# Will this change to a Trainium2 kernel pass its check?

The kernel runs 3 model parts in a row (falcon3, mt5d, qwen306) on the 8 cores of one Trainium2 chip. It is written with Tile and Bass and kept as a source tree under src/, which a build step joins into one file. The check builds it, runs it in the instruction-level simulator with the race detector on, and compares the outputs with a reference. The source before the change passes.

## The change

~~~diff
--- a/src/falcon3/wo.py
+++ b/src/falcon3/wo.py
@@ -47,5 +47,5 @@
 def send_squares(k):
     k.x.gather(k.f.ssq_all[:], k.f.ssq[:], "R p f -> S (R p) f")
 def send_residual(k):
-    k.x.scatter(k.f.x1_own[:], k.f.x1b[:], "R p S f -> S p R f", block=True)
+    k.x.scatter(k.f.x1_own[:], k.f.x1b[:], "R p S f -> S p R f")
 
--- a/src/mt5d/plan.py
+++ b/src/mt5d/plan.py
@@ -1,21 +1,21 @@
 from src.common.arena import BF16, F32
-from src.common.stages import F_ATT, F_DOWN, F_DOWN2, F_FFN, F_FFN2, F_FRONT, M_CO, M_CROSS, M_FFN, M_MID, M_OUT, M_QKV, M_SELF, Q_ATT, Q_QKV
+from src.common.stages import F_DOWN2, F_FFN, F_FFN2, M_CO, M_CROSS, M_FFN, M_MID, M_OUT, M_QKV, M_SELF, Q_ATT, Q_QKV
 class Plan:
     def __init__(self, a):
         self.w_in = {}
         D = a.region("D")
-        self.mem = D.take("m_mem", [128, 2, 768], BF16, (F_FRONT, F_ATT))
-        self.memT = D.take("m_memT", [128, 6, 160], BF16, (F_FRONT, F_ATT))
-        self.wck = D.take("m_wck", [128, 6, 384], BF16, (F_FRONT, F_ATT))
-        self.wcv = D.take("m_wcv", [128, 6, 384], BF16, (F_FRONT, F_ATT))
+        self.mem = D.take("m_mem", [128, 2, 768], BF16, (F_FFN, M_QKV))
+        self.memT = D.take("m_memT", [128, 6, 160], BF16, (F_FFN, M_QKV))
+        self.wck = D.take("m_wck", [128, 6, 384], BF16, (F_FFN, M_QKV))
+        self.wcv = D.take("m_wcv", [128, 6, 384], BF16, (F_FFN, M_QKV))
         X = a.region("X")
-        self.ck = X.take("m_ck", [128, 3, 160], BF16, (F_ATT, F_DOWN))
-        self.cv = X.take("m_cv", [128, 384], BF16, (F_ATT, F_DOWN))
-        self.cv2 = X.take("m_cv2", [32, 384], BF16, (F_ATT, F_DOWN))
-        D = a.region("D")
-        self.ck_all = D.take("m_ck_all", [128, 8, 480], BF16, (F_FFN, M_CROSS))
-        self.cv_all = D.take("m_cv_all", [128, 8, 384], BF16, (F_FFN, M_CROSS))
-        self.cv_tail = D.take("m_cv_tail", [128, 768], BF16, (F_FFN, M_CROSS))
+        self.ck = X.take("m_ck", [128, 3, 160], BF16, (M_QKV, M_SELF))
+        self.cv = X.take("m_cv", [128, 384], BF16, (M_QKV, M_SELF))
+        self.cv2 = X.take("m_cv2", [32, 384], BF16, (M_QKV, M_SELF))
+        C = a.region("C")
+        self.ck_all = C.take("m_ck_all", [128, 8, 480], BF16, (M_SELF, M_CROSS))
+        self.cv_all = C.take("m_cv_all", [128, 8, 384], BF16, (M_SELF, M_CROSS))
+        self.cv_tail = C.take("m_cv_tail", [128, 768], BF16, (M_SELF, M_CROSS))
         A = a.region("A")
         for n, last in (("wq", M_QKV), ("wk", M_QKV), ("wv", M_QKV), ("wo", M_MID), ("wcq", M_MID)):
             setattr(self, n, A.take("m_" + n, [128, 6, 768], BF16, (F_FFN, last)))
--- a/src/mt5d/qkv.py
+++ b/src/mt5d/qkv.py
@@ -40,7 +40,7 @@
     p = k.m
     k.x.gather(p.k_all[:], p.k[:].rearrange("p i n -> p (i n)"), "R p f -> S p R f")
     for u in range(2):
-        k.x.gather(p.v_all[u][:], p.v[12 * u:12 * u + 12, :], "R p f -> S (R p) f")
+        k.x.gather(p.v_all[u][:], p.v[12 * u:12 * u + 12, :], "R p f -> S (R p) f", block=u == 1)
 def query(k, name, bank, factor=None, sums=None):
     p = k.m
     w = getattr(p, name)
--- a/src/qwen306/plan.py
+++ b/src/qwen306/plan.py
@@ -6,12 +6,12 @@
         B = a.region("B1")
         self.v_past = B.take("q_v_past", [128, 16, 4, 128], BF16, (F_FFN2 + 1, Q_ATT))
         self.k_rows = B.take("q_k_rows", [128, 16, 4, 128], BF16, (F_FFN2 + 1, Q_QKV))
-        C = a.region("C")
-        self.kT = C.take("q_kT", [128, 16, 512], BF16, (M_SELF, Q_ATT))
-        self.gate = C.take("q_gate", [128, 8, 384], BF16, (M_SELF, Q_FFN))
-        self.up = C.take("q_up", [128, 8, 384], BF16, (M_SELF, Q_FFN))
-        self.sum1 = C.take("q_sum1", [128, 8, 128], BF16, (M_CO, Q_OUT))
-        self.sum2 = C.take("q_sum2", [128, 8, 128], BF16, (M_CO, Q_OUT))
+        self.kT = a.region("C", 16).take("q_kT", [128, 16, 512], BF16, (M_SELF, Q_ATT))
+        D = a.region("D")
+        self.gate = D.take("q_gate", [128, 8, 384], BF16, (M_SELF, Q_FFN))
+        self.up = D.take("q_up", [128, 8, 384], BF16, (M_SELF, Q_FFN))
+        self.sum1 = a.region("X").take("q_sum1", [128, 8, 128], BF16, (M_CO, Q_OUT))
+        self.sum2 = a.region("B0", 29.5).take("q_sum2", [128, 8, 128], BF16, (M_CO, Q_OUT))
         A = a.region("A")
         late = (M_SELF, Q_OUT)
         self.wq = A.take("q_wq", [128, 8, 256], BF16, late)
--- a/src/schedule.py
+++ b/src/schedule.py
@@ -23,8 +23,7 @@
         k.c.load_core(k)
         load.qkv(k)
         load.wo(k)
-        m_load.memory(k)
-        load.gate_up(k, 0, "gate")
+        load.gate_up(k, 0)
         k.c.make_rest(k)
         front.run(k, attention.start)
         front.own_x(k)
@@ -36,12 +35,7 @@
         attention.second(k)
     attention.send(k, 1)
     with Section(k):
-        memory.turn(k)
-        warm(k, 4, 4)
-        memory.project(k)
-        k.w.hold(warm(k, 4, 1))
-        load.gate_up(k, 0, "up")
-        warm(k, 4, 9)
+        warm(k, 4, 14)
     for t in range(2):
         with Section(k):
             wo.run(k, t)
@@ -61,6 +55,7 @@
             load.gate_up(k, group)
         load.down(k)
         m_load.first(k, "kvq")
+        m_load.memory(k)
         m_load.second(k)
         ffn.finish(k, lambda: tables(k, SILU))
         down.first(k)
@@ -87,7 +82,9 @@
     memory.send(k)
     with Section(k):
         qkv.query(k, "wq", 4, factor)
-        warm(k, 7, 10)
+        memory.turn(k)
+        warm(k, 4, 2)
+        memory.project(k)
     with Section(k):
         m_attention.run(k)
         out.add_to_x(k, "wo", 7)
~~~

## Review

The diff moves memory.turn and memory.project in src/schedule.py from the section after attention.send(k, 1) to the section of qkv.query "wq", and memory.send stands just above the latter section. In what order do load, turn, project and send stand in the source file before the change?

~~~text
$ cat -n src/schedule.py | sed -n '14,93p'
14	    p = k.f
15	    with Section(k):
16	        tables(k, LN_EXP)
17	        k.rank = k.pe.partition_id()
18	        load.x(k)
19	        k.c.make(k)
20	        load.gain(k)
21	        load.turn_rows(k)
22	        k.c.load(k)
23	        k.c.load_core(k)
24	        load.qkv(k)
25	        load.wo(k)
26	        m_load.memory(k)
27	        load.gate_up(k, 0, "gate")
28	        k.c.make_rest(k)
29	        front.run(k, attention.start)
30	        front.own_x(k)
31	        warm(k, 7, 2)
32	        attention.first(k)
33	        k.section.uses("PVAG", *k.c.all)
34	    attention.send(k, 0)
35	    with Section(k):
36	        attention.second(k)
37	    attention.send(k, 1)
38	    with Section(k):
39	        memory.turn(k)
40	        warm(k, 4, 4)
41	        memory.project(k)
42	        k.w.hold(warm(k, 4, 1))
43	        load.gate_up(k, 0, "up")
44	        warm(k, 4, 9)
45	    for t in range(2):
46	        with Section(k):
47	            wo.run(k, t)
48	        wo.send(k, t)
49	    with Section(k):
50	        wo.squares(k)
51	        wo.residual(k)
52	        k.w.hold(warm(k, 4, 23))
53	        load.gate_up(k, 1)
54	    wo.send_squares(k)
55	    wo.send_residual(k)
56	    with Section(k):
57	        ffn.start(k, 0)
58	    with Section(k):
59	        ffn.start(k, 1)
60	        for group in (2, 3):
61	            load.gate_up(k, group)
62	        load.down(k)
63	        m_load.first(k, "kvq")
64	        m_load.second(k)
65	        ffn.finish(k, lambda: tables(k, SILU))
66	        down.first(k)
67	        down.product(k, (4, 5))
68	    down.send(k, 0)
69	def mt5d(k):
70	    p = k.m
71	    with Section(k):
72	        down.product(k, range(6, 13))
73	        k.w.hold(k.f.tile_in[9])
74	        m_load.third(k)
75	        q_load.keys(k, 0, 2)
76	    with Section(k):
77	        tables(k, LN_EXP)
78	        qkv.begin(k, reduce.add_up(k, 0, 4, k.V))
79	        qkv.mask(k)
80	        down.product(k, (13,))
81	        factor = p.norm.factors(k.bank[5], p.small[0:32, 15:16])
82	        down.product(k, (14, 15))
83	        k.section.uses("VA", p.small)
84	    with Section(k):
85	        qkv.keys_values(k, factor)
86	    qkv.send(k)
87	    memory.send(k)
88	    with Section(k):
89	        qkv.query(k, "wq", 4, factor)
90	        warm(k, 7, 10)
91	    with Section(k):
92	        m_attention.run(k)
93	        out.add_to_x(k, "wo", 7)
~~~

Line 87 of src/schedule.py shows memory.send above the section at 88 to 90 into which the diff puts memory.turn and memory.project, so send would precede project in program order. From these lines and the diff's names: where are turn, project and send defined, and who touches ck, cv, cv2, ck_all, cv_all, cv_tail?

~~~text
$ grep -rnE 'def (turn|project|send|memory|warm|hold)\b|\.(ck|cv|cv2|ck_all|cv_all|cv_tail|memT|wck|wcv|mem)\b' src
src/schedule.py:170:    into = (*f.mix_all, *f.x1_all, f.ssq_all, f.x1_own, *f.part_in, m.k_all, *m.v_all, m.ck_all, m.cv_all, m.h_all, m.part_in, m.next_in, q.sum1, q.sum2)
src/qwen306/ffn.py:10:def send(k, dst, src):
src/qwen306/qkv.py:17:def project(k, sums):
src/qwen306/qkv.py:35:def turn(k, full, v_full):
src/common/warm.py:1:def warm(k, bank, count):
src/common/stream.py:17:    def hold(self, *marks):
src/common/exchange.py:16:    def send(self, dst, src, block, **pattern):
src/mt5d/reduce.py:19:def send(k):
src/mt5d/cross.py:55:    k.section.uses("P", p.q, p.ck_all, p.cv_all, p.cv_tail, *p.cp, *p.cpT, p.mix, k.c.ident)
src/mt5d/plan.py:7:        self.mem = D.take("m_mem", [128, 2, 768], BF16, (F_FRONT, F_ATT))
src/mt5d/plan.py:8:        self.memT = D.take("m_memT", [128, 6, 160], BF16, (F_FRONT, F_ATT))
src/mt5d/plan.py:9:        self.wck = D.take("m_wck", [128, 6, 384], BF16, (F_FRONT, F_ATT))
src/mt5d/plan.py:10:        self.wcv = D.take("m_wcv", [128, 6, 384], BF16, (F_FRONT, F_ATT))
src/mt5d/plan.py:12:        self.ck = X.take("m_ck", [128, 3, 160], BF16, (F_ATT, F_DOWN))
src/mt5d/plan.py:13:        self.cv = X.take("m_cv", [128, 384], BF16, (F_ATT, F_DOWN))
src/mt5d/plan.py:14:        self.cv2 = X.take("m_cv2", [32, 384], BF16, (F_ATT, F_DOWN))
src/mt5d/plan.py:16:        self.ck_all = D.take("m_ck_all", [128, 8, 480], BF16, (F_FFN, M_CROSS))
src/mt5d/plan.py:17:        self.cv_all = D.take("m_cv_all", [128, 8, 384], BF16, (F_FFN, M_CROSS))
src/mt5d/plan.py:18:        self.cv_tail = D.take("m_cv_tail", [128, 768], BF16, (F_FFN, M_CROSS))
src/mt5d/memory.py:3:def turn(k):
src/mt5d/memory.py:10:            full = k.pe.transpose(b[:, n * j:n * j + n], p.mem[0:n, t, pairs(j)], c.ident[0:n, 0:n])
src/mt5d/memory.py:12:        p.memT_in.append(line.up(copy(p.memT[:, :, 128 * t:128 * t + n], b[:, 0:6 * n].rearrange("p (j n) -> p j n", j=6))))
src/mt5d/memory.py:13:    k.section.uses("P", p.mem, p.memT, c.ident)
src/mt5d/memory.py:15:def project(k):
src/mt5d/memory.py:21:            mm = k.pe.matmul(b[:, 160 * m:160 * m + 160], p.wck[:, j, 128 * m:128 * m + 128], p.memT[:, j, :],
src/mt5d/memory.py:25:    k.V.up(k.dve.tensor_copy(p.ck[:], b[:, 0:480].rearrange("p (m n) -> p m n", m=3)))
src/mt5d/memory.py:26:    for t, n, dst, bank in ((0, 128, p.cv, 7), (1, 32, p.cv2, 5)):
src/mt5d/memory.py:29:            mm = k.pe.matmul(b[0:n, 0:384], p.memT[:, j, 128 * t:128 * t + n], p.wcv[:, j, :], start=j == 0, stop=j == 5)
src/mt5d/memory.py:32:    k.section.uses("P", p.wck, p.wcv, p.memT)
src/mt5d/memory.py:33:    k.section.uses("VA", p.ck, p.cv, p.cv2, k.bank[5], k.bank[6], k.bank[7])
src/mt5d/memory.py:34:def send(k):
src/mt5d/memory.py:36:    k.x.gather(p.ck_all[:], p.ck[:].rearrange("p m n -> p (m n)"), "R p f -> S p R f")
src/mt5d/memory.py:37:    k.x.gather(p.cv_all[:], p.cv[:], "R p f -> S p R f")
src/mt5d/memory.py:38:    k.x.gather(k.tail_all[:, :], p.cv2[:], "R p f -> S (R p) f")
src/mt5d/memory.py:41:    k.sp.dma_start(out=p.cv_tail[:].rearrange("p (a f) -> p a f", a=2), in_=k.tail_all[:, :].rearrange("(a p) f -> p a f", a=2))
src/mt5d/memory.py:45:    return k.m.ck_all[64 * i:64 * i + 64, 4 * a:4 * a + 4, 160 * j + lo:160 * j + hi]
src/mt5d/memory.py:48:        return k.m.cv_tail[:, 64 * h:64 * h + 64]
src/mt5d/memory.py:49:    return k.m.cv_all[:, 4 * (h // 6) + tile, 64 * (h % 6):64 * (h % 6) + 64]
src/mt5d/ffn.py:40:def send(k):
src/mt5d/load.py:11:def memory(k):
(49 lines in all)
~~~

The grep puts turn, project and send in src/mt5d/memory.py lines 3, 15 and 34, with send gathering p.ck, p.cv and p.cv2 into ck_all, cv_all and k.tail_all; exchange.send is at src/common/exchange.py:16. From that file: what do turn, project and send emit, in which banks, and does anything in send wait for or postpone behind project?

~~~text
$ cat -n src/mt5d/memory.py | sed -n '1,50p'
1	from src.common.arena import BF16
2	from src.common.tokens import pairs
3	def turn(k):
4	    p, c = k.m, k.c
5	    p.memT_in = []
6	    k.P.wait(*p.w_in["mem"])
7	    for t, n, bank, line, copy in ((0, 128, 7, k.V, k.dve.tensor_copy), (1, 32, 6, k.A, k.act.copy)):
8	        b = k.bank[bank].bitcast(BF16)
9	        for j in range(6):
10	            full = k.pe.transpose(b[:, n * j:n * j + n], p.mem[0:n, t, pairs(j)], c.ident[0:n, 0:n])
11	        line.wait(k.P.up(full))
12	        p.memT_in.append(line.up(copy(p.memT[:, :, 128 * t:128 * t + n], b[:, 0:6 * n].rearrange("p (j n) -> p j n", j=6))))
13	    k.section.uses("P", p.mem, p.memT, c.ident)
14	    k.section.uses("VA", k.bank[6], k.bank[7])
15	def project(k):
16	    p = k.m
17	    k.P.wait(*p.memT_in, *p.w_in["wck"], *p.w_in["wcv"])
18	    b = k.bank[6]
19	    for m in range(3):
20	        for j in range(6):
21	            mm = k.pe.matmul(b[:, 160 * m:160 * m + 160], p.wck[:, j, 128 * m:128 * m + 128], p.memT[:, j, :],
22	                             start=m == 0 and j == 0, stop=j == 5, skip_group_check=True)
23	    p.keys_done = k.P.up(mm)
24	    k.V.wait(p.keys_done)
25	    k.V.up(k.dve.tensor_copy(p.ck[:], b[:, 0:480].rearrange("p (m n) -> p m n", m=3)))
26	    for t, n, dst, bank in ((0, 128, p.cv, 7), (1, 32, p.cv2, 5)):
27	        b = k.bank[bank]
28	        for j in range(6):
29	            mm = k.pe.matmul(b[0:n, 0:384], p.memT[:, j, 128 * t:128 * t + n], p.wcv[:, j, :], start=j == 0, stop=j == 5)
30	        k.A.wait(k.P.up(mm))
31	        k.A.up(k.act.copy(dst[:], b[0:n, 0:384]))
32	    k.section.uses("P", p.wck, p.wcv, p.memT)
33	    k.section.uses("VA", p.ck, p.cv, p.cv2, k.bank[5], k.bank[6], k.bank[7])
34	def send(k):
35	    p = k.m
36	    k.x.gather(p.ck_all[:], p.ck[:].rearrange("p m n -> p (m n)"), "R p f -> S p R f")
37	    k.x.gather(p.cv_all[:], p.cv[:], "R p f -> S p R f")
38	    k.x.gather(k.tail_all[:, :], p.cv2[:], "R p f -> S (R p) f")
39	def tail(k):
40	    p = k.m
41	    k.sp.dma_start(out=p.cv_tail[:].rearrange("p (a f) -> p a f", a=2), in_=k.tail_all[:, :].rearrange("(a p) f -> p a f", a=2))
42	def keys(k, h, lo, hi):
43	    m, i = h // 2, h % 2
44	    a, j = m // 3, m % 3
45	    return k.m.ck_all[64 * i:64 * i + 64, 4 * a:4 * a + 4, 160 * j + lo:160 * j + hi]
46	def values(k, h, tile):
47	    if tile == 4:
48	        return k.m.cv_tail[:, 64 * h:64 * h + 64]
49	    return k.m.cv_all[:, 4 * (h // 6) + tile, 64 * (h % 6):64 * (h % 6) + 64]
~~~

send at src/mt5d/memory.py:34-38 holds three plain x.gather calls with no wait of its own; turn writes banks 6 and 7, project banks 5, 6 and 7. The diff also alters block on gather and scatter. From src/common/exchange.py: what does a gather emit, and where does its block go?

~~~text
$ grep -rnE '.*' src/common/exchange.py
1:from concourse import mybir
2:from concourse.libnrt import ArmIdentity, get_dma_mask_from_physical
3:ARMS = 128
4:def core_of(arm, rank):
5:    first = int(arm) - int(arm) % 8
6:    chip = [ArmIdentity(first + q, n=ARMS) for q in range(8)]
7:    return next(a.pa for a in chip if a.logical % 8 == rank)
8:def route(arm, source, target):
9:    return get_dma_mask_from_physical(core_of(arm, source).phys, core_of(arm, target).phys)
10:class Exchange:
11:    def __init__(self, k, sems, shared):
12:        self.tc = k.tc
13:        self.block = k.tc.collective(replica_groups=[list(range(8))], sems=sems, shared_outs=shared)
14:        self.cc = self.block.__enter__()
15:        self.free = list(self.cc.sems)
16:    def send(self, dst, src, block, **pattern):
17:        sem = self.free.pop(0)
18:        inc = self.cc.remote_dma_broadcast_einops(dst, src, remote_sem=sem, **pattern)
19:        self.cc.wait_inc(sem, inc, acquire=[dst], block_collective=block)
20:    def gather(self, dst, src, pattern, block=False):
21:        self.send(dst, src, block, repeat=pattern)
22:    def scatter(self, dst, src, pattern, block=False):
23:        self.send(dst, src, block, rearrange=pattern)
24:    def to_first(self, dst, slot, src):
25:        sem = self.free.pop(0)
26:        for arm in self.tc.SwitchCoreId([mybir.EngineType.Pool], n=ARMS):
27:            rank, target = arm.logical % 8, core_of(arm, 0)
28:            self.cc.remote_dma(slot(rank), src, remote_sem=sem, pid=target.pnc, routing_id=target.rid,
29:                               dma_engine_mask=route(arm, rank, 0))
30:            if rank == 0:
31:                self.cc.wait_inc(sem, sum(route(arm, r, 0).bit_count() for r in range(8)), acquire=[dst])
32:    def close(self):
33:        self.block.__exit__(None, None, None)
~~~

A gather at src/common/exchange.py:16-21 emits remote_dma_broadcast_einops and then cc.wait_inc with block_collective; those lines do not show when the source is read or whether anything is postponed. From these names: where does the library define collective, remote_dma_broadcast_einops, wait_inc and block_collective?

~~~text
$ grep -rnE 'block_collective|def (collective|remote_dma_broadcast_einops|wait_inc)\b|deferred|pending_(collective|send|wait)' lib/concourse
(library or docs, not printed)
~~~

The grep points to lib/concourse/tile.py: lines 607 to 716 mention the blocking wait, and wait_inc is defined at line 727. The start time of a send is still open. From lib/concourse/tile.py around line 655: what does the blocking wait do that is taken from the residual scatter?

~~~text
$ cat -n lib/concourse/tile.py | sed -n '645,724p'
(library or docs, not printed)
~~~

Open hazards: unwritten ck, cv and cv2; bank 4 shared by query and warm; bank 6 or 7 overwritten by turn; moved tiles overlapping; the lost blocking wait. From the diff's src/mt5d/qkv.py: how does query use bank 4, and what waits guard it?

~~~text
$ cat -n src/mt5d/qkv.py | sed -n '1,66p'
1	from src.common.kernel import ACT, ALU
2	from src.common.products import columns, plain
3	def begin(k, y0):
4	    p = k.m
5	    src = k.f.y0T[:, 0:6, :]
6	    p.norm.begin(src, "mt5d_g_a", y0, p.h)
7	    k.G.wait(y0)
8	    p.x_in = k.G.up(k.pool.tensor_copy(p.x[:], src))
9	    k.section.uses("AVG", k.f.y0T, p.x)
10	def mask(k):
11	    c = k.c
12	    k.dve.tensor_scalar(k.m.mask[:], c.key_at[:], c.core[:, 0:1], -1.0e30, ALU.is_gt, ALU.mult)
13	    k.section.uses("V", k.m.mask, c.key_at, c.core)
14	def factored(k, out, bank, full, factor):
15	    n = out.shape[2]
16	    k.V.wait(full, factor)
17	    b = k.bank[bank][:, 0:192].rearrange("p (i n) -> p i n", i=6)[:, :, 0:n]
18	    return k.V.up(k.dve.tensor_tensor(out, b, k.m.r[:, 0:n].unsqueeze(1).to_broadcast([128, 6, n]), ALU.mult))
19	def keys_values(k, factor):
20	    p = k.m
21	    k.P.wait(p.norm.ready, *p.w_in["wk"])
22	    keys = factored(k, p.k[:], 6, columns(k, k.bank[6], p.wk, p.h, 6, 6, 32, plain), factor)
23	    col = p.small[0:32, 15:16]
24	    for bank, lo, hi in ((7, 0, 512), (5, 512, 768)):
25	        b = k.bank[bank]
26	        k.P.wait(*p.w_in["wv"])
27	        for j in range(6):
28	            mm = k.pe.matmul(b[0:32, 0:hi - lo], p.h[:, j, :], p.wv[:, j, lo:hi], start=j == 0, stop=j == 5)
29	        full = k.P.up(mm)
30	        if bank == 7:
31	            k.V.wait(full, factor)
32	            k.V.up(k.dve.tensor_scalar(p.v[:, lo:hi], b[0:32, 0:hi - lo], col, None, ALU.mult))
33	        else:
34	            k.A.wait(full, factor)
35	            k.A.up(k.act.activation(p.v[:, lo:hi], b[0:32, 0:hi - lo], ACT.Copy, scale=col))
36	    k.section.uses("P", p.h, p.wk, p.wv)
37	    k.section.finish(keys, p.k)
38	    k.section.uses("VA", p.v, p.small, p.r, k.bank[5], k.bank[6], k.bank[7])
39	def send(k):
40	    p = k.m
41	    k.x.gather(p.k_all[:], p.k[:].rearrange("p i n -> p (i n)"), "R p f -> S p R f")
42	    for u in range(2):
43	        k.x.gather(p.v_all[u][:], p.v[12 * u:12 * u + 12, :], "R p f -> S (R p) f")
44	def query(k, name, bank, factor=None, sums=None):
45	    p = k.m
46	    w = getattr(p, name)
47	    if sums is not None:
48	        factor = p.norm.factors(k.bank[sums])
49	    k.P.wait(p.norm.ready, *p.w_in[name])
50	    p.q_in = factored(k, p.q[:], bank, columns(k, k.bank[bank], w, p.h, 6, 6, 32, plain), factor)
51	    k.section.uses("P", w, p.h)
52	    k.section.uses("V", p.q, p.r, k.bank[bank])
~~~

query at src/mt5d/qkv.py:44-52 fills bank 4 on P, then V reads it in factored (lines 16-18) after full and factor; nothing there makes P wait for that V read. From the diff's warm(k, 4, 2) between turn and project: what does warm in src/common/warm.py write, and does it wait for any reader of the bank?

~~~text
$ cat -n src/common/warm.py | sed -n '1,20p'
1	def warm(k, bank, count):
2	    k.P.wait(k.c.zero_in)
3	    for _ in range(count):
4	        mm = k.pe.matmul(k.bank[bank][:], k.c.zero[:, 0:128], k.c.zero[:], start=True, stop=True)
5	    k.section.uses("P", k.c.zero, k.bank[bank])
6	    return k.P.up(mm)
~~~

warm at src/common/warm.py:1-6 overwrites the whole bank and waits only for zero_in, so it takes no wait for the V read of bank 4. From k.section.uses and Section in these files: where are the two defined, and what is a Section?

~~~text
$ grep -rnE 'class Section|def (uses|finish|__enter__|__exit__|wait|up|take|region|hold)\b|tile_critical|critical|race|unwritten|add_dep|no_sync|self\.section' src/common
src/common/arena.py:26:    def region(self, name, at=0.0, size=None):
src/common/arena.py:35:    def take(self, name, shape, dtype, live):
src/common/lines.py:5:    def up(self, ins, by=1):
src/common/lines.py:13:    def wait(self, *marks):
src/common/lines.py:21:class Section:
src/common/lines.py:24:    def __enter__(self):
src/common/lines.py:27:        self.body = self.k.tc.tile_critical(done=self.done)
src/common/lines.py:31:    def finish(self, mark, *tensors):
src/common/lines.py:34:    def uses(self, engines, *tensors):
src/common/lines.py:37:    def __exit__(self, *exc):
src/common/stream.py:17:    def hold(self, *marks):
src/common/kernel.py:13:        self.counters, self.section = [], None
~~~

A Section is a tile_critical at src/common/lines.py:21-37, beside up and wait at lines 5 and 13; how uses orders accesses was not shown. From that file: what do uses, finish and wait attach to the critical block, and does any of them order P with V inside one section?

~~~text
$ cat -n src/common/lines.py | sed -n '1,60p'
1	class Counter:
2	    def __init__(self, k, name):
3	        self.sem, self.n, self.base = k.tc.alloc_semaphore(name), 0, 0
4	        k.counters.append(self)
5	    def up(self, ins, by=1):
6	        ins.then_inc(self.sem, by)
7	        self.n += by
8	        return self, self.n
9	class Line(Counter):
10	    def __init__(self, k, eng, name):
11	        super().__init__(k, name)
12	        self.eng, self.seen, self.name = eng, {}, name
13	    def wait(self, *marks):
14	        for m in marks:
15	            if m is None:
16	                continue
17	            who, n = m
18	            if n > who.base and n > self.seen.get(who, 0):
19	                self.eng.wait_ge(who.sem, n - who.base)
20	                self.seen[who] = n
21	class Section:
22	    def __init__(self, k):
23	        self.k, self.done, self.rest = k, {}, {}
24	    def __enter__(self):
25	        for c in self.k.counters:
26	            c.base = c.n
27	        self.body = self.k.tc.tile_critical(done=self.done)
28	        self.body.__enter__()
29	        self.k.section = self
30	        return self
31	    def finish(self, mark, *tensors):
32	        who, n = mark
33	        self.done.setdefault((who.sem, n - who.base), []).extend(t[:] for t in tensors)
34	    def uses(self, engines, *tensors):
35	        for t in tensors:
36	            self.rest.setdefault(id(t), (t, set()))[1].update(engines)
37	    def __exit__(self, *exc):
38	        if exc[0] is None:
39	            for c in self.k.counters:
40	                if c.n > c.base:
41	                    self.finish((c, c.n))
42	            for t, engines in self.rest.values():
43	                lines = [getattr(self.k, e) for e in engines]
44	                lines = [c for c in lines if c.n > c.base]
45	                assert lines, f"no engine of {engines} has a mark here: {t.name}"
46	                for c in lines:
47	                    self.finish((c, c.n), t)
48	        self.k.section = None
49	        return self.body.__exit__(*exc)
~~~

Lines 21-49 of src/common/lines.py attach completion marks and add no wait between P and V, so inside one section P and V are ordered by explicit waits alone; the start order was not shown. memory.send of the diff still precedes the writers of ck, cv and cv2. In lib/concourse/tile.py: does Tile refuse a tile read before any write?

~~~text
$ grep -rnE '([Rr]ead|used) (of|before|from).{0,30}(writ|uninit|initiali)|[Uu]ninitiali[sz]ed|not been written|never (been )?written|no (prior )?write|unwritten' lib/concourse/tile.py
(nothing)
~~~

lib/concourse/tile.py matched none of those phrasings for a read before a write, so Tile's own reaction stays unshown. The gather of ck ahead of project and the bank 4 write by warm are both live. Elsewhere in the library: which component reports unwritten or foreign bytes?

~~~text
$ grep -rnE '(raise|Error|report|detect|check|flag).{0,60}([Uu]ninit|[Uu]nwritten|another tensor|stale (read|byte|data)|[Rr]ace[ _]detect)|([Uu]ninit|[Uu]nwritten|[Rr]ace[ _]detect).{0,60}(raise|[Ee]rror|report|check|flag)' lib/concourse
(library or docs, not printed)
~~~

The library grep showed that the simulator raises reads of unwritten or foreign bytes by default and, with race detection on, raises races too; those lines did not show which comes first. Bank 4 lacks a P-after-V wait, and memory.send precedes project. The region overlaps, the turn and project banks and the moved blocking wait remain open. Which failure does the check report?

## Verdict

1. The change puts turn, warm(k, 4, 2) and project after query "wq", whose product uses bank 4. Before, warm(k, 7, 10) followed query.
2. query fills bank 4 on P; V reads it in src/mt5d/qkv.py:16-18. turn makes P wait only for w_in["mem"] (src/mt5d/memory.py:6), and warm only for zero_in (src/common/warm.py:2). The P wait on memT_in is at memory.py:17, after warm. src/common/lines.py:21-49 adds no wait inside a section. So warm.py:4 overwrites bank 4 with no order against the V read: a data race.
3. memory.send (src/schedule.py:87) stays ahead of the new project, so memory.py:36-38 would read ck, cv and cv2 before memory.py:25 and 31 write them. Before, project stood at line 41. The simulator raises such reads by default, so a bad read is the rival outcome.
4. The diff blocks the second v gather, and memory.send comes after it in program order. Pool therefore likely reaches the ck send late, while P and V likely reach bank 4 early. An entry wait of the section on the gather would reverse that; this is open.
5. Also open: overlaps of the tiles moved to C, D, X and B0, turn and project on banks 5 to 7, and the removed residual block, since stages, arena and the remaining readers were not opened.
6. The bank 4 race weighs most; data race is the likely report.

Forecast: data race.

## The check

~~~text
tile_stack_falcon3_mt5d_qwen306.py: 41 modules, 1729 lines
E   concourse.bass_interp.WorkerRaceCondition: Worker process crashed during simulation: 1 (exit code 1), 2 (exit code 1), 3 (exit code 1), 4 (exit code 1), 5 (exit code 1), 6 (exit code 1), 7 (exit code 1), 8 (exit code 1)
E   Worker 1 raised bass_rust.PsumBankConflict: PSUM bank conflict (core 0): PE WRITE(bank4) and the earlier DVE READ(bank4) both use PSUM bank 4, partitions 0-31, and nothing orders them: the earlier instruction is DVE instruction #84 and engine PE is only synchronized with DVE instructions through #83. Two engines may not access one 2048-byte PSUM bank within the same 32-partition quadrant at the same time, reads included and whether or not their bytes overlap (here partitions 0-127 on DVE and 0-127 on PE): the bank is one single-ported RAM per partition and the hardware does not arbitrate. On trn2 the NEFF runs to completion and NRT reports TRAINIUM_NC_ERROR_TYPE_PSUM_COLLISION (NRT_EXEC_COMPLETED_WITH_ERR, code 1004), a colliding read can return corrupted data and a colliding Activation or DVE write is mostly dropped; measured for every pairing of a PE write, an Activation read or write and a DVE read or write in one block, clean across quadrants and across banks. Order the two with a semaphore wait, or put them on different banks. (neuron-cc's scheduler fences such pairs, in a p
E   Prior Instruction I-1909 : DVE TensorTensor wait:S[dve]>=64 out=[dt.bfloat16@timed_kernel/m_q_203_set:[[192, 128], [1, 192]]] in=[dt.float32@bank4_set:[[512, 128], [1, 192]], dt.float32@timed_kernel/m_r_202_set:[[32, 128], [0, 6], [1, 32]]] op=AluOpType.mult  update:S[dve]++1 layer=timed_kernel
E   Current Instruction I-1926 :  PE Matmult out=[dt.float32@bank4_set:[[512, 128], [1, 512]]] in=[dt.bfloat16@timed_kernel/c_zero_102_set:[[512, 128], [1, 512]], dt.bfloat16@timed_kernel/c_zero_102_set:[[512, 128], [1, 128]]] start_tensor_calc=True stop_tensor_calc=True tile_size=(128, 128) tile_position=(0, 0)  layer=timed_kernel
E   Prior READ AP: PhysicalAccessPattern(ap=[[512, 128], [1, 192]], offset=0, dtype=dt.float32, dynamic_ap_info=None, memref='bank4', memsetref='bank4_set', shape_register=None, bass_ap=None)
E   Current WRITE AP: PhysicalAccessPattern(ap=[[512, 128], [1, 512]], offset=0, dtype=dt.float32, dynamic_ap_info=None, memref='bank4', memsetref='bank4_set', shape_register=None, bass_ap=None)
E   Prior Instruction Traceback:
E     File "test_sim_stack_falcon3_mt5d_qwen306.py", line 1161, in test_tile_stack_falcon3_mt5d_qwen306
E       _rtest()
E     File "test_sim_stack_falcon3_mt5d_qwen306.py", line 867, in test_tile_stack_falcon3_mt5d_qwen306
E       _ret = tile_stack_falcon3_mt5d_qwen306_kernel(tc, ins, outs)
E     File "src/main.py:6, in tile_stack_falcon3_mt5d_qwen306_kernel
E       schedule__run(tc, ins, outs)
E     File "src/schedule.py:171, in schedule__run
E       schedule__mt5d(k)
E     File "src/schedule.py:84, in schedule__mt5d
E       mt5d_qkv__query(k, "wq", 4, factor)
E     File "src/mt5d/qkv.py:50, in mt5d_qkv__query
E       p.q_in = mt5d_qkv__factored(k, p.q[:], bank, common_products__columns(k, k.bank[bank], w, p.h, 6, 6, 32, common_products__plain), factor)
E     File "src/mt5d/qkv.py:18, in mt5d_qkv__factored
E       return k.V.up(k.dve.tensor_tensor(out, b, k.m.r[:, 0:n].unsqueeze(1).to_broadcast([128, 6, n]), common_kernel__ALU.mult))
E   Current Instruction Traceback:
E     File "test_sim_stack_falcon3_mt5d_qwen306.py", line 1161, in test_tile_stack_falcon3_mt5d_qwen306
E       _rtest()
E     File "test_sim_stack_falcon3_mt5d_qwen306.py", line 867, in test_tile_stack_falcon3_mt5d_qwen306
E       _ret = tile_stack_falcon3_mt5d_qwen306_kernel(tc, ins, outs)
E     File "src/main.py:6, in tile_stack_falcon3_mt5d_qwen306_kernel
E       schedule__run(tc, ins, outs)
E     File "src/schedule.py:171, in schedule__run
E       schedule__mt5d(k)
E     File "src/schedule.py:86, in schedule__mt5d
E       common_warm__warm(k, 4, 2)
E     File "src/common/warm.py:4, in common_warm__warm
E       mm = k.pe.matmul(k.bank[bank][:], k.c.zero[:, 0:128], k.c.zero[:], start=True, stop=True)
E   (The other workers' errors are in this exception's `raised`, and on stderr.)
1 failed
~~~

## Finding the cause

The message names PE warm at src/schedule.py:86 writing bank 4 against the DVE read of query at line 84, with DVE ordered only through #83; it does not show the ck read ahead of project. From that traceback: what is the order around line 82 in the changed source, and what follows project that could take the three sends?

~~~text
$ cat -n src/schedule.py | sed -n '48,112p'
48	    wo.send_squares(k)
49	    wo.send_residual(k)
50	    with Section(k):
51	        ffn.start(k, 0)
52	    with Section(k):
53	        ffn.start(k, 1)
54	        for group in (2, 3):
55	            load.gate_up(k, group)
56	        load.down(k)
57	        m_load.first(k, "kvq")
58	        m_load.memory(k)
59	        m_load.second(k)
60	        ffn.finish(k, lambda: tables(k, SILU))
61	        down.first(k)
62	        down.product(k, (4, 5))
63	    down.send(k, 0)
64	def mt5d(k):
65	    p = k.m
66	    with Section(k):
67	        down.product(k, range(6, 13))
68	        k.w.hold(k.f.tile_in[9])
69	        m_load.third(k)
70	        q_load.keys(k, 0, 2)
71	    with Section(k):
72	        tables(k, LN_EXP)
73	        qkv.begin(k, reduce.add_up(k, 0, 4, k.V))
74	        qkv.mask(k)
75	        down.product(k, (13,))
76	        factor = p.norm.factors(k.bank[5], p.small[0:32, 15:16])
77	        down.product(k, (14, 15))
78	        k.section.uses("VA", p.small)
79	    with Section(k):
80	        qkv.keys_values(k, factor)
81	    qkv.send(k)
82	    memory.send(k)
83	    with Section(k):
84	        qkv.query(k, "wq", 4, factor)
85	        memory.turn(k)
86	        warm(k, 4, 2)
87	        memory.project(k)
88	    with Section(k):
89	        m_attention.run(k)
90	        out.add_to_x(k, "wo", 7)
91	        p.norm.begin(p.x[:], "mt5d_g_c", p.x_in, p.h)
92	        warm(k, 2, 3)
93	        qkv.query(k, "wcq", 1, sums=0)
94	        k.G.wait(p.q_in)
95	    down.send(k, 1)
96	    memory.tail(k)
97	    with Section(k):
98	        q_load.keys(k, 2, 8)
99	        q_load.front(k)
100	        cross.run(k)
101	        out.add_to_x(k, "wco", 1)
102	        p.norm.begin(p.x[:], "mt5d_g_m", p.x_in)
103	        p.norm.scaled(k.bank[2], p.hn[:], (3, 3))
104	        k.section.uses("V", p.hn)
105	    k.x.gather(p.h_all[:], p.hn[:].rearrange("p i n -> p (i n)"), "R p f -> S p R f")
106	    with Section(k):
107	        tables(k, GELU)
108	        reduce.add_up(k, 1, 4, k.A)
109	    with Section(k):
110	        k.w.hold_for(p.h_all)
111	        q_load.values(k, 0, 5)
112	        m_ffn.run(k)
~~~

Lines 82 to 87 show memory.send ahead of turn and project, and line 88 opens the next section, so sends can go between 87 and 88. The tiles moved to C, D, X and B0 are still open. From a.region in the diff's plan files: which tiles are taken in which region, with what offset and stages?

~~~text
$ grep -rnE '\.take\(|region\(' src
src/qwen306/plan.py:6:        B = a.region("B1")
src/qwen306/plan.py:7:        self.v_past = B.take("q_v_past", [128, 16, 4, 128], BF16, (F_FFN2 + 1, Q_ATT))
src/qwen306/plan.py:8:        self.k_rows = B.take("q_k_rows", [128, 16, 4, 128], BF16, (F_FFN2 + 1, Q_QKV))
src/qwen306/plan.py:9:        self.kT = a.region("C", 16).take("q_kT", [128, 16, 512], BF16, (M_SELF, Q_ATT))
src/qwen306/plan.py:10:        D = a.region("D")
src/qwen306/plan.py:11:        self.gate = D.take("q_gate", [128, 8, 384], BF16, (M_SELF, Q_FFN))
src/qwen306/plan.py:12:        self.up = D.take("q_up", [128, 8, 384], BF16, (M_SELF, Q_FFN))
src/qwen306/plan.py:13:        self.sum1 = a.region("X").take("q_sum1", [128, 8, 128], BF16, (M_CO, Q_OUT))
src/qwen306/plan.py:14:        self.sum2 = a.region("B0", 29.5).take("q_sum2", [128, 8, 128], BF16, (M_CO, Q_OUT))
src/qwen306/plan.py:15:        A = a.region("A")
src/qwen306/plan.py:17:        self.wq = A.take("q_wq", [128, 8, 256], BF16, late)
src/qwen306/plan.py:18:        self.wk = A.take("q_wk", [128, 8, 128], BF16, late)
src/qwen306/plan.py:19:        self.wv = A.take("q_wv", [128, 8, 128], BF16, late)
src/qwen306/plan.py:20:        self.wo = A.take("q_wo", [128, 2, 1024], BF16, late)
src/qwen306/plan.py:21:        self.down = A.take("q_down", [128, 3, 1024], BF16, late)
src/qwen306/plan.py:22:        E = a.region("E", 0, 8)
src/qwen306/plan.py:24:        self.qpad = E.take("q_qpad", [128, 16, 32], BF16, live)
src/qwen306/plan.py:25:        self.qrow = E.take("q_qrow", [128, 4, 32], BF16, live)
src/qwen306/plan.py:26:        self.x = E.take("q_x", [128, 8, 16], F32, live)
src/qwen306/plan.py:27:        self.x0 = E.take("q_x0", [128, 8, 16], BF16, live)
src/qwen306/plan.py:28:        self.h = E.take("q_h", [128, 8, 16], BF16, live)
src/qwen306/plan.py:29:        self.hg = E.take("q_hg", [128, 8, 16], F32, live)
src/qwen306/plan.py:30:        self.sq = E.take("q_sq", [128, 8, 16], BF16, live)
src/qwen306/plan.py:31:        self.r = E.take("q_r", [128, 16], F32, live)
src/qwen306/plan.py:32:        self.col = E.take("q_col", [16, 1], F32, live)
src/qwen306/plan.py:33:        self.u, self.usq, self.ur, self.t = (E.take("q_" + n, [128, 48], F32, live) for n in ("u", "usq", "ur", "t"))
src/qwen306/plan.py:34:        self.q = E.take("q_q", [128, 16, 2], BF16, live)
src/qwen306/plan.py:35:        self.k = E.take("q_k", [128, 16], BF16, live)
src/qwen306/plan.py:36:        self.v = E.take("q_v", [16, 128], BF16, live)
src/qwen306/plan.py:37:        self.s2 = E.take("q_s2", [128, 16], F32, live)
src/qwen306/plan.py:38:        self.small = E.take("q_small", [128, 8], F32, live)
src/qwen306/plan.py:39:        self.p = E.take("q_p", [128, 528], BF16, live)
src/qwen306/plan.py:40:        self.pT = E.take("q_pT", [128, 5, 32], BF16, live)
src/qwen306/plan.py:41:        self.mix = E.take("q_mix", [128, 2, 16], BF16, live)
src/qwen306/plan.py:42:        self.part = [E.take(f"q_part{i}", [128, 128], BF16, live) for i in range(2)]
src/qwen306/plan.py:43:        self.g = E.take("q_g", [128, 2, 48], F32, live)
src/qwen306/plan.py:44:        self.act = E.take("q_act", [128, 48], F32, live)
src/qwen306/plan.py:45:        self.hid = E.take("q_hid", [128, 3, 16], BF16, live)
src/qwen306/plan.py:46:        S = a.region("S", 8, 5)
src/qwen306/plan.py:47:        self.y2T = S.take("q_y2T", [128, 8, 16], F32, (Q_FFN, Q_OUT))
(143 lines in all)
~~~

The grep showed offsets and stages for the qwen306 tiles, but its listing stopped before the mt5d and falcon3 ones and does not show that the moved regions are free of overlap. The race and the early memory.send are settled from printed lines. Does the kernel pass with warm on bank 5 and memory.send after project?

The message names PE writing bank 4 in warm (src/common/warm.py:4, from src/schedule.py:86) against the DVE read of bank 4 in factored (src/mt5d/qkv.py:18, from line 84). PE knows DVE through #83; the read is #84. turn makes P wait only for w_in["mem"], warm only for zero_in, and the P wait on memT_in comes after warm. The diff's warm(k, 4, 2) set it off. Bank 5 is used by neither query nor turn, and project reaches it later on P, behind warm. Beside it, the diff leaves memory.send at line 82, ahead of project at line 87, whose copies at src/mt5d/memory.py:25 and 31 fill the ck, cv and cv2 that send reads; the patch puts send after that section.

~~~diff
--- a/src/schedule.py
+++ b/src/schedule.py
@@ -79,12 +79,12 @@
     with Section(k):
         qkv.keys_values(k, factor)
     qkv.send(k)
-    memory.send(k)
     with Section(k):
         qkv.query(k, "wq", 4, factor)
         memory.turn(k)
-        warm(k, 4, 2)
+        warm(k, 5, 2)
         memory.project(k)
+    memory.send(k)
     with Section(k):
         m_attention.run(k)
         out.add_to_x(k, "wo", 7)
~~~

The conflict on bank 4 should go, and the gathers should read ck, cv and cv2 after project wrote them. The check likely passes; the rest of the risk lies in the moved tiles of C, D, X and B0 and in the removed block of the residual scatter.

~~~text
tile_stack_falcon3_mt5d_qwen306.py: 41 modules, 1729 lines
Relative error of output 0 in the simulator: 4.502e-03
Relative error of output 1 in the simulator: 7.206e-03
Relative error of output 2 in the simulator: 7.350e-03
1 passed
~~~

The fix was run again with one part left out at a time (lines of the changed kernel):
- src/schedule.py:82: needed; without it: E   IndexError: pop from empty list
- src/schedule.py:86: needed; without it: E   concourse.bass_interp.WorkerRaceCondition: Worker process crashed during simulation: 1 (exit code 1), 2 (exit code 1), 3 (exit code 1), 4 (exit code 1), 5 (exit code 1), 6 (exit code 1), 7 (exit c
- src/schedule.py:88: needed; without it: E   concourse.bass_interp.WorkerFailure: Worker process crashed during simulation: 1 (exit code 1), 2 (exit code 1), 3 (exit code 1), 5 (exit code 1), 6 (exit code 1), 8 (exit code 1)

## Why

In the changed src/schedule.py, query "wq" has DVE read PSUM bank 4 (src/mt5d/qkv.py:18), and warm(k, 4, 2), later in the same section, has PE write that bank (src/common/warm.py:4). Nothing orders the two: turn's only P wait names w_in["mem"], warm's names zero_in, and the wait on memT_in comes after warm. Worker 1 raised PsumBankConflict: PE was synchronized with DVE only through #83, while the read is #84. With the fix except its line-86 part, the run again ended in WorkerRaceCondition. The diff also left memory.send ahead of project, which writes the ck, cv and cv2 that send reads; no run isolates that fault. In these versions, warm after query "wq" in the same section failed on bank 4, which query's DVE step reads, and held on bank 7 before the change and on bank 5 in the passing version.

Read before the verdict: src/schedule.py:14-93, src/mt5d/memory.py:1-50, lib/concourse/tile.py:645-724, src/mt5d/qkv.py:1-66, src/common/warm.py:1-20, src/common/lines.py:1-60.
